# Will this change to a Trainium2 kernel pass its check?

The kernel runs 3 model parts in a row (tinyllama, hgrn, minicpm2) on the 8 cores of one Trainium2 chip. It is written with Tile and Bass and kept as a source tree under src/, which a build step joins into one file. The check builds it, runs it in the instruction-level simulator with the race detector on, and compares the outputs with a reference. The source before the change passes.

## The change

~~~diff
--- a/src/common/arena.py
+++ b/src/common/arena.py
@@ -4,6 +4,7 @@
 from src.common.epochs import INDEX
 ALIGN = 64
 LIMIT = 207 * 1024
+SMALL = 1024
 @dataclass(frozen=True)
 class Buf:
     name: str
@@ -21,18 +22,33 @@
         return INDEX[self.born] <= INDEX[other.dies] and INDEX[other.born] <= INDEX[self.dies]
 def each(name, shape, dtype, born, dies):
     return [Buf(f"{name}{c}", shape, dtype, born, dies) for c in range(COUNT)]
-def pack(bufs):
-    at, placed = {}, []
-    for b in sorted(bufs, key=lambda b: (INDEX[b.born] - INDEX[b.dies], -b.bytes)):
-        taken = sorted((at[p.name], at[p.name] + p.bytes) for p in placed if p.meets(b))
+def fit(order):
+    at, top, placed = {}, 0, []
+    for b in order:
         spot = 0
-        for lo, hi in taken:
+        for lo, hi in sorted((at[p.name], at[p.name] + p.bytes) for p in placed if p.meets(b)):
             if spot + b.bytes <= lo:
                 break
             spot = max(spot, hi)
         at[b.name] = spot
+        top = max(top, spot + b.bytes)
         placed.append(b)
-    top = max(at[b.name] + b.bytes for b in bufs)
+    return at, top
+def pack(bufs, rounds=600):
+    order = sorted(bufs, key=lambda b: (b.bytes < SMALL, INDEX[b.born] - INDEX[b.dies], -b.bytes))
+    large = sum(b.bytes >= SMALL for b in bufs)
+    at, top = fit(order)
+    seed = 1
+    for _ in range(rounds):
+        if top <= LIMIT:
+            break
+        seed = (seed * 1103515245 + 12345) % 2**31
+        i, j = seed // 7 % large, seed // 7919 % large
+        trial = list(order)
+        trial.insert(j, trial.pop(i))
+        found = fit(trial)
+        if found[1] <= top:
+            order, (at, top) = trial, found
     assert top <= LIMIT, f"the plan needs {top} bytes a partition"
     return at
 class Arena:
--- a/src/common/boxes.py
+++ b/src/common/boxes.py
@@ -1,23 +1,21 @@
 from src.common.arena import Buf
-from src.common.chunks import COUNT, HALF, HALVES, WIDTH
+from src.common.chunks import COUNT, HALF, WIDTH
 from src.common.types import BF16, CORES, F32, P
 HID_TILES = 8
 PLAN = [
     *[Buf(f"box{c}{i}", (P, CORES * 2 * WIDTH), BF16, "start", "end") for c in range(COUNT) for i in range(2)],
     *[Buf(f"row_box{c}{i}", (CORES, WIDTH), F32, "start", "end") for c in range(COUNT) for i in range(2)],
-    *[Buf(f"y_box{i}", (HALF, CORES, 2 * P), BF16, "start", "end") for i in range(HALVES)],
     Buf("hid_box", (P, CORES * HID_TILES * WIDTH), BF16, "start", "end"),
 ]
 class Boxes:
     def __init__(self, arena):
         self.wide = [[arena.take(f"box{c}{i}") for i in range(2)] for c in range(COUNT)]
         self.rows = [[arena.take(f"row_box{c}{i}") for i in range(2)] for c in range(COUNT)]
-        self.y = [arena.take(f"y_box{i}") for i in range(HALVES)]
         self.hid = arena.take("hid_box")
         self.turn, self.row_turn = [0] * COUNT, [0] * COUNT
     def all(self):
         pairs = [box for kind in (self.wide, self.rows) for pair in kind for box in pair]
-        return [box[:] for box in (*pairs, *self.y, self.hid)]
+        return [box[:] for box in (*pairs, self.hid)]
     def next(self, c, width=WIDTH, parts=2):
         box = self.wide[c][self.turn[c] % 2]
         self.turn[c] += 1
@@ -26,6 +24,12 @@
         box = self.rows[c][self.row_turn[c] % 2]
         self.row_turn[c] += 1
         return box[:]
+    def outputs(self):
+        n = CORES * 2 * P
+        flat = [self.hid[0:HALF, i * n : (i + 1) * n] for i in range(CORES * HID_TILES * WIDTH // n)]
+        spare, busy = self.wide[0][(self.turn[0] + 1) % 2], self.wide[1][(self.turn[1] + 1) % 2]
+        flat += [spare[0:HALF, 0:n], busy[0:HALF, n // 2 : n + n // 2]]
+        return [x.rearrange("p (r f) -> p r f", r=CORES) for x in flat]
     def hidden(self, first, tiles):
         lo, n = first * CORES * WIDTH, tiles * CORES * WIDTH
         return self.hid[:, lo : lo + n].rearrange("p (r i t) -> p r i t", r=CORES, i=tiles)
--- a/src/common/outputs.py
+++ b/src/common/outputs.py
@@ -1,16 +1,22 @@
+from src.common.arena import each
 from src.common.chunks import HALF, HALVES, WIDTH
 from src.common.types import BF16, P
-def send(kit, c, y, tok, out):
-    nc = kit.nc
-    ps = kit.bank("tr", [HALF, HALVES, 2, P], dtype=BF16)
-    for i in range(HALVES):
-        for j in range(2):
-            nc.tensor.transpose(ps[:, i, j, :], y[:, j, i * HALF : (i + 1) * HALF], kit.consts.ident[:])
-    nc.scalar.copy(tok[:], ps[:].rearrange("p i j f -> p i (j f)"))
-    owners = out.shape[-1] // (2 * P)
-    for i, got in enumerate(kit.boxes.y):
-        kit.line.gather(got[:], tok[:, i, :], "R p f -> S p R f")
+PLAN = [b for layer in range(2) for b in each(f"y_tok{layer}_", (HALF, HALVES, 2 * P), BF16, "h_close", "m_close")]
+class Outputs:
+    def __init__(self, kit):
+        self.kit, self.places = kit, kit.boxes.outputs()
+    def turn(self, layer, c, y):
+        nc = self.kit.nc
+        tok = self.kit.take(f"y_tok{layer}_{c}")
+        ps = self.kit.bank("tr", [HALF, HALVES, 2, P], dtype=BF16)
+        for i in range(HALVES):
+            for j in range(2):
+                nc.tensor.transpose(ps[:, i, j, :], y[:, j, i * HALF : (i + 1) * HALF], self.kit.consts.ident[:])
+        nc.scalar.copy(tok[:], ps[:].rearrange("p i j f -> p i (j f)"))
+        return tok
+    def store(self, c, i, tok, out):
+        got, owners = self.places.pop(0), out.shape[-1] // (2 * P)
+        self.kit.line.gather(got, tok[:, i, :], "R p f -> S p R f")
         lo = c * WIDTH + i * HALF
-        store = nc.sync.dma_start(out=out[lo : lo + HALF, :].rearrange("p (r f) -> p r f", r=owners), in_=got[:, 0:owners, :])
-    return store
+        self.kit.nc.sync.dma_start(out=out[lo : lo + HALF, :].rearrange("p (r f) -> p r f", r=owners), in_=got[:, 0:owners, :])
 
--- a/src/hgrn/close.py
+++ /dev/null
@@ -1,4 +0,0 @@
-from src.common import outputs
-def store(kit, c):
-    return outputs.send(kit, c, kit.kept["h_y"][c], kit.take(f"h_y_tok{c}"), kit.outs[1])
-
--- a/src/hgrn/enter.py
+++ b/src/hgrn/enter.py
@@ -1,17 +1,21 @@
 from src.common import norms
 from src.common.exchange import ROWS
 from src.common.types import ACT
-def run(kit, c):
+def prepare(kit, c):
     nc = kit.nc
     y = kit.kept["t_y"][c]
-    gy, sq, ss = (kit.take(f"h_{name}{c}") for name in ("gy", "sq0", "ss0"))
+    gy, sq = kit.take(f"h_gy{c}"), kit.take(f"h_sq0{c}")
     nc.scalar.activation(sq[:], y[:], ACT.Square)
     for j in range(2):
         nc.vector.tensor_scalar_mul(gy[:, j, :], y[:, j, :], kit.vectors.col("h_g_a", j))
+    kit.kept["h_ready"] = (gy, sq)
+def send(kit, c):
+    (gy, sq), ss = kit.kept.pop("h_ready"), kit.take(f"h_ss0{c}")
     norms.square_sums(kit, [sq[:, j, :] for j in range(2)], ss[:])
     gy_all, ss_all = kit.boxes.next(c), kit.boxes.next_row(c)
+    kit.line.gather(gy_all, gy[:])
+    landed = kit.line.last
     kit.line.gather(ss_all, ss[:], ROWS)
-    kit.line.gather(gy_all, gy[:])
     kit.kept.setdefault("h_in", []).append((gy_all, ss_all))
-    return kit.line.last
+    return landed
 
--- a/src/hgrn/oproj.py
+++ b/src/hgrn/oproj.py
@@ -13,7 +13,7 @@
     got = kit.boxes.next(c)[0:CT]
     kit.line.gather(got, kit.kept["h_mixT"][c][:])
     kit.kept.setdefault("h_mix_all", []).append(got)
-def run(kit, c, after=None):
+def run(kit, c):
     nc = kit.nc
     w, mix, y = kit.kept["h_w_o"], kit.kept["h_mix_all"][c], kit.kept["t_y"][c]
     t = mix.shape[-1]
@@ -25,10 +25,10 @@
         nc.vector.scalar_tensor_tensor(x1[:, j, :], ps[:, j, :], kit.vectors.col("h_b_o", j), y[:, j, :], ALU.add, ALU.add)
         nc.vector.tensor_scalar_mul(gx[:, j, :], x1[:, j, :], kit.vectors.col("h_g_m", j))
     nc.scalar.activation(sq[:], x1[:], ACT.Square)
+    gx_all, ss_all = kit.boxes.next(c), kit.boxes.next_row(c)
+    kit.line.gather(gx_all, gx[:])
     norms.square_sums(kit, [sq[:, j, :] for j in range(2)], ss[:])
-    gx_all, ss_all = kit.boxes.next(c), kit.boxes.next_row(c)
     kit.line.gather(ss_all, ss[:], ROWS)
-    kit.line.gather(gx_all, gx[:], after=after)
     kit.kept.setdefault("h_x1", []).append(x1)
     kit.kept.setdefault("h_feed", []).append((gx_all, ss_all))
 
--- a/src/hgrn/plan.py
+++ b/src/hgrn/plan.py
@@ -9,24 +9,23 @@
     Buf("h_w_o", (CT, 2 * CORES, OWN), BF16, "t_attend", "h_mix"),
     *weights.bufs("h_w_gate", KT, HID, 1, "t_attend", "h_ffn"),
     *weights.bufs("h_w_up", KT, HID, 1, "t_attend", "h_ffn"),
-    *weights.bufs("h_w_down", CORES * len(HID_TILES), OWN, 1, "h_project", "h_ffn"),
+    *weights.bufs("h_w_down", CORES * len(HID_TILES), OWN, 1, "h_project", "h_close"),
     Buf("h_half_bias", (CT, 2), F32, "start", "h_mix"),
-    *each("h_gy", (P, 2, WIDTH), BF16, "t_ffn1", "h_project"),
-    *each("h_sq0", (P, 2, WIDTH), BF16, "t_ffn1", "h_project"),
-    *each("h_ss0", (1, WIDTH), F32, "t_ffn1", "h_project"),
+    *each("h_gy", (P, 2, WIDTH), BF16, "t_ffn1", "h_mix"),
+    *each("h_sq0", (P, 2, WIDTH), BF16, "t_ffn1", "h_mix"),
+    *each("h_ss0", (1, WIDTH), F32, "t_ffn1", "h_mix"),
     *each("h_rstd0_col", (HALF, HALVES), F32, "h_project", "h_mix"),
     *each("h_rstd0", (P, WIDTH), F32, "h_project", "h_mix"),
     *[Buf(f"h_{name}{m}", (CT, 3 if name == "pre" else 1, WIDTH), F32, "h_project", "h_mix") for m in range(2) for name in SCRATCH],
     *[b for m in range(2) for b in each(f"h_trail{m}_", (CT, 1, WIDTH), F32, "h_project", "h_mix")],
     *each("h_mixT", (CT, 2, WIDTH), BF16, "h_project", "h_mix"),
     *each("h_x1", (P, 2, WIDTH), F32, "h_mix", "h_close"),
-    *each("h_sq", (P, 2, WIDTH), BF16, "h_mix", "h_mix"),
+    *each("h_sq", (P, 2, WIDTH), BF16, "h_mix", "h_ffn"),
     *each("h_gx", (P, 2, WIDTH), BF16, "h_mix", "h_ffn"),
     *each("h_ss", (1, WIDTH), F32, "h_mix", "h_ffn"),
     *each("h_rstd_col", (HALF, HALVES), F32, "h_ffn", "h_ffn"),
     *each("h_rstd", (P, WIDTH), F32, "h_ffn", "h_ffn"),
-    *each("h_hid", (P, len(HID_TILES), WIDTH), BF16, "h_ffn", "h_ffn"),
-    *each("h_y", (P, 2, WIDTH), BF16, "h_ffn", "m_ffn"),
-    *each("h_y_tok", (HALF, HALVES, OWN), BF16, "m_attend", "m_ffn"),
+    *each("h_hid", (P, len(HID_TILES), WIDTH), BF16, "h_ffn", "h_close"),
+    *each("h_y", (P, 2, WIDTH), BF16, "h_ffn", "m_close"),
 ]
 
--- a/src/hgrn/project.py
+++ b/src/hgrn/project.py
@@ -16,17 +16,20 @@
     rstd, mixT = kit.take(f"h_rstd0{c}"), kit.take(f"h_mixT{c}")
     factors = norms.Factors(kit, ss_all[0:OWNERS, :], kit.take(f"h_rstd0_col{c}"), rstd, D)
     kit.kept.setdefault("h_mixT", []).append(mixT)
-    return [lambda m=m: tile(kit, c, m, gy_all, factors, mixT) for m in range(2)]
-def tile(kit, c, m, gy_all, factors, mixT):
+    banks = {}
+    out = []
+    for m in range(2):
+        out += [lambda m=m, i=i: group(kit, m, i, gy_all, factors, banks) for i in (2, 1, 0)]
+        out.append(lambda m=m: scan(kit, c, m, [banks.pop((m, i)) for i in range(3)], rstd, mixT))
+    return out
+def group(kit, m, i, gy_all, factors, banks):
     w = kit.kept["h_w_yuf"]
-    ps = [kit.bank("acc", [CT, mixT.shape[-1]]) for _ in range(3)]
-    if m == 0:
+    if m == 0 and i == 2:
         factors.sums()
-    for i in (2, 1, 0):
-        accumulate(kit.nc, ps[i][:], [(w.at(k, i * CH + m * CT, CT), gy_all[:, k // 2, k % 2, :]) for k in range(KT)])
-        if m == 0 and i == 2:
-            factors.spread()
-    scan(kit, c, m, ps, factors.out, mixT)
+    ps = banks[m, i] = kit.bank("acc", [CT, factors.out.shape[-1]])
+    accumulate(kit.nc, ps[:], [(w.at(k, i * CH + m * CT, CT), gy_all[:, k // 2, k % 2, :]) for k in range(KT)])
+    if m == 0 and i == 2:
+        factors.spread()
 def scan(kit, c, m, ps, rstd, mixT):
     nc = kit.nc
     pre, side, keep, lose, feed = (kit.arena.again(f"h_{name}{m}") for name in ("pre", "side", "keep", "lose", "feed"))
--- a/src/minicpm2/attention.py
+++ b/src/minicpm2/attention.py
@@ -1,7 +1,7 @@
 from src.common import softmax
 from src.common.types import BF16, P
 from src.minicpm2.config import E, G, HEADS, PAIRS, PAST, POS_TILES
-def run(kit):
+def scores(kit):
     nc = kit.nc
     qb, kT = kit.kept.pop("m_qb"), kit.kept.pop("m_kT")
     s = kit.bank("wide", [HEADS, 1024])
@@ -17,9 +17,10 @@
         nc.tensor.transpose(ps[:, slot, :], p[:, j * P : (j + 1) * P], kit.consts.ident[0:HEADS, 0:HEADS])
     nc.vector.tensor_copy(pT[:, 0 : POS_TILES + 1, :], ps[:])
     nc.vector.tensor_mul(diag[:, 0, :], kit.consts.ident[0:HEADS, 0:HEADS], p[:, PAST : PAST + 1].to_broadcast([HEADS, HEADS]))
-    mix(kit, pT, diag)
-def mix(kit, pT, diag):
+    kit.kept["m_weights"] = (pT, diag)
+def mix(kit):
     nc = kit.nc
+    pT, diag = kit.kept.pop("m_weights")
     values = kit.kept["m_v_sb"][:].rearrange("p b n -> p (b n)")
     ps = kit.bank("acc", [P, 3, HEADS])
     nc.tensor.matmul(ps[:, 0:2, :], kit.kept["m_v_rep"][:], diag[:], start=True, stop=False)
--- a/src/minicpm2/oproj.py
+++ b/src/minicpm2/oproj.py
@@ -6,7 +6,7 @@
 def loads(kit):
     kit.kept["m_w_o"] = w = kit.take("m_w_o")
     return [whole(w, kit.ins["minicpm2_w_o"].rearrange("(g e) n -> e g n", e=E))]
-def run(kit, after=None):
+def run(kit):
     nc = kit.nc
     w, mix, part, got = kit.kept.pop("m_w_o"), kit.take("m_mix"), kit.take("m_part"), kit.boxes.next(COUNT - 1, B, KT)
     one = kit.bank("acc", [E, B * G])
@@ -16,7 +16,7 @@
     for m in range(KT):
         accumulate(nc, ps[:, m, :], [(w[:, g, m * P : (m + 1) * P], mix[:, :, g]) for g in range(G)])
     nc.scalar.copy(part[:], ps[:])
-    kit.line.gather(got, part[:], after=after)
+    kit.line.gather(got, part[:])
     kit.kept["m_x1"] = x1 = kit.take("m_x1")
     add_parts(kit, got, kit.kept["m_x"], x1[:])
 def add_parts(kit, got, x, out):
--- a/src/minicpm2/plan.py
+++ b/src/minicpm2/plan.py
@@ -7,7 +7,7 @@
 PLAN = [
     *weights.bufs("m_k_sb", B, POS_TILES * E, CACHE_PARTS, "h_project", "h_ffn"),
     Buf("m_v_sb", (P, B, POS_TILES * E), BF16, "h_ffn", "m_attend"),
-    Buf("m_kT", (P, PAIRS, ROW), BF16, "h_ffn", "m_attend"),
+    Buf("m_kT", (P, PAIRS, ROW), BF16, "h_mix", "m_attend"),
     Buf("m_w_once", (P, KT, (G + 2) * E), BF16, "h_mix", "h_ffn"),
     Buf("m_w_qkv", (P, KT, QKV), BF16, "h_ffn", "m_qkv"),
     Buf("m_w_o", (E, G, D), BF16, "h_ffn", "m_mix"),
@@ -17,7 +17,7 @@
     Buf("m_rot", (P, P), BF16, "start", "m_qkv"),
     Buf("m_pick", (P, E), BF16, "start", "m_mix"),
     Buf("m_spread", (B, HEADS), BF16, "start", "m_attend"),
-    Buf("m_qb", (P, (PAIRS + 1) * HEADS), BF16, "h_close", "m_attend"),
+    Buf("m_qb", (P, (PAIRS + 1) * HEADS), BF16, "h_ffn", "m_attend"),
     Buf("m_sq", (P, KT, B), BF16, "m_qkv", "m_ffn"),
     Buf("m_xg", (P, KT, B), F32, "m_qkv", "m_qkv"),
     Buf("m_h", (P, KT, B), BF16, "m_qkv", "m_qkv"),
@@ -30,7 +30,7 @@
     Buf("m_top", (HEADS, 1), F32, "m_attend", "m_attend"),
     Buf("m_sum", (HEADS, 1), F32, "m_attend", "m_attend"),
     Buf("m_pT", (P, POS_TILES + 3, HEADS), BF16, "m_attend", "m_attend"),
-    Buf("m_diag", (HEADS, 2, HEADS), BF16, "h_close", "m_attend"),
+    Buf("m_diag", (HEADS, 2, HEADS), BF16, "h_ffn", "m_attend"),
     Buf("m_halves", (P, HEADS), BF16, "m_attend", "m_mix"),
     Buf("m_mix", (E, B, G), BF16, "m_mix", "m_mix"),
     Buf("m_part", (P, KT, B), BF16, "m_mix", "m_ffn"),
--- a/src/schedule.py
+++ b/src/schedule.py
@@ -1,13 +1,13 @@
-from src.common import boxes, consts, steps, workspace
+from src.common import boxes, consts, outputs, steps, workspace
 from src.common.arena import Arena
 from src.common.banks import Banks
 from src.common.chunks import COUNT
 from src.common.evac import Evac
 from src.common.exchange import Line
 from src.common.kit import Kit
+from src.common.outputs import Outputs
 from src.common.stream import Stream
 from src.common.types import PE
-from src.hgrn import close as h_close
 from src.hgrn import enter as h_enter
 from src.hgrn import ffn as h_ffn
 from src.hgrn import oproj as h_oproj
@@ -23,7 +23,6 @@
 from src.minicpm2 import qkv as m_qkv
 from src.minicpm2 import setup as m_setup
 from src.tinyllama import attention as t_attention
-from src.tinyllama import close as t_close
 from src.tinyllama import embed as t_embed
 from src.tinyllama import ffn as t_ffn
 from src.tinyllama import oproj as t_oproj
@@ -31,7 +30,7 @@
 from src.tinyllama import qkv as t_qkv
 from src.tinyllama import vectors as t_vectors
 def run(tc, ins, outs):
-    plan = [*consts.PLAN, *workspace.PLAN, *boxes.PLAN, *t_plan.PLAN, *h_plan.PLAN, *m_plan.PLAN]
+    plan = [*consts.PLAN, *workspace.PLAN, *boxes.PLAN, *outputs.PLAN, *t_plan.PLAN, *h_plan.PLAN, *m_plan.PLAN]
     with tc.sbuf_pool(name="arena", bufs=1) as sbuf, tc.psum_pool(name="banks", bufs=1) as psum:
         arena = Arena(sbuf, plan)
         mail = boxes.Boxes(arena)
@@ -71,46 +70,54 @@
     for c in range(COUNT):
         mark = t_oproj.run(kit, c)
     push(late[6:] + t_ffn.down_loads(kit), after=mark)
-    steps.run(t_ffn.gate_up(kit, 0).wave_steps(4))
-    second = t_ffn.gate_up(kit, 1)
-    tail = second.steps()
-    steps.run(tail[:1])
+    wave = t_ffn.gate_up(kit, 0).wave_steps(4)
+    steps.run(wave[:1])
     push(h_project.loads(kit) + h_oproj.loads(kit) + h_ffn.loads(kit))
-    steps.run(t_ffn.down(kit, 0))
-    second.hold = h_enter.run(kit, 0)
-    steps.run(tail[1:])
-    push(m_cache.key_loads(kit))
-    steps.run(t_ffn.down(kit, 1))
+    steps.run(wave[1:])
 def second_layer(kit):
     push = kit.stream.push
-    push(h_ffn.down_loads(kit))
+    ahead = t_ffn.gate_up(kit, 1)
+    tail = ahead.steps()
+    steps.run(tail[:1])
+    steps.run(t_ffn.down(kit, 0))
+    h_enter.prepare(kit, 0)
+    steps.run(tail[1:2])
+    ahead.hold = h_enter.send(kit, 0)
+    steps.run(tail[2:])
+    push(h_ffn.down_loads(kit) + m_cache.key_loads(kit) + m_qkv.loads(kit))
     steps.run(h_project.steps(kit, 0))
     h_oproj.send(kit, 0)
-    h_enter.run(kit, 1)
-    stored = t_close.store(kit, 0)
-    h_oproj.run(kit, 0, after=stored)
+    steps.run(t_ffn.down(kit, 1))
+    h_enter.prepare(kit, 1)
+    h_oproj.run(kit, 0)
+    h_enter.send(kit, 1)
+    m_cache.turn_keys(kit, Evac(kit.nc), range(0, 4))
     steps.run(h_project.steps(kit, 1))
     h_oproj.send(kit, 1)
-    push(m_qkv.loads(kit) + m_cache.value_loads(kit))
-    steps.run(h_ffn.gate_up(kit, 0).steps())
-    stored = t_close.store(kit, 1)
-    h_oproj.run(kit, 1)
-    m_cache.turn_keys(kit, Evac(kit.nc))
+    push(m_cache.value_loads(kit))
     m_setup.blanks(kit)
     m_qkv.double(kit)
-    second = h_ffn.gate_up(kit, 1)
-    second.hold = stored
-    steps.run(second.steps())
+    steps.run(h_ffn.gate_up(kit, 0).steps())
+    h_oproj.run(kit, 1)
     steps.run(h_ffn.down(kit, 0))
+    m_cache.turn_keys(kit, Evac(kit.nc), range(4, 12))
+    steps.run(h_ffn.gate_up(kit, 1).steps())
+    push(m_oproj.loads(kit) + m_ffn.loads(kit))
     steps.run(h_ffn.down(kit, 1))
-    push(m_oproj.loads(kit) + m_ffn.loads(kit))
 def third_layer(kit):
     m_qkv.enter(kit)
+    done = Outputs(kit)
+    toks = [[done.turn(layer, c, kit.kept[name][c]) for c in range(COUNT)] for layer, name in enumerate(("t_y", "h_y"))]
     m_qkv.run(kit)
-    m_attention.run(kit)
-    stored = h_close.store(kit, 0)
-    m_oproj.run(kit, after=stored)
+    m_attention.scores(kit)
+    for c in range(COUNT):
+        for i in range(2):
+            done.store(c, i, toks[0][c], kit.outs[0])
+    m_attention.mix(kit)
+    m_oproj.run(kit)
+    for c in range(COUNT):
+        for i in range(2):
+            done.store(c, i, toks[1][c], kit.outs[1])
     m_ffn.run(kit)
-    h_close.store(kit, 1)
     m_close.run(kit)
 
--- a/src/tinyllama/close.py
+++ /dev/null
@@ -1,4 +0,0 @@
-from src.common import outputs
-def store(kit, c):
-    return outputs.send(kit, c, kit.kept["t_y"][c], kit.take(f"t_y_tok{c}"), kit.outs[0])
-
--- a/src/tinyllama/oproj.py
+++ b/src/tinyllama/oproj.py
@@ -29,10 +29,10 @@
     nc.scalar.activation(sq[:], ps[:], ACT.Square)
     for j in range(2):
         nc.vector.tensor_scalar_mul(gx[:, j, :], ps[:, j, :], kit.vectors.col("t_g_m", j))
+    gx_all, ss_all = kit.boxes.next(c), kit.boxes.next_row(c)
+    kit.line.gather(gx_all, gx[:])
     norms.square_sums(kit, [sq[:, j, :] for j in range(2)], ss[:])
-    gx_all, ss_all = kit.boxes.next(c), kit.boxes.next_row(c)
     kit.line.gather(ss_all, ss[:], ROWS)
-    kit.line.gather(gx_all, gx[:])
     kit.kept.setdefault("t_x1", []).append(x1)
     kit.kept.setdefault("t_feed", []).append((gx_all, ss_all))
     return first
--- a/src/tinyllama/plan.py
+++ b/src/tinyllama/plan.py
@@ -35,9 +35,8 @@
     *each("t_rstd", (P, WIDTH), F32, "t_ffn", "t_ffn1"),
     *weights.bufs("t_w_gate", KT, HID, GU_PARTS, "start", "t_ffn1"),
     *weights.bufs("t_w_up", KT, HID, GU_PARTS, "start", "t_ffn1"),
-    *weights.bufs("t_w_down", CORES * len(HID_TILES), OWN, 2, "start", "t_ffn1"),
-    *each("t_hid", (P, len(HID_TILES), WIDTH), BF16, "t_ffn", "t_ffn1"),
-    *each("t_y", (P, 2, WIDTH), BF16, "t_ffn1", "h_mix"),
-    *each("t_y_tok", (HALF, HALVES, OWN), BF16, "h_project", "h_mix"),
+    *weights.bufs("t_w_down", CORES * len(HID_TILES), OWN, 2, "start", "h_project"),
+    *each("t_hid", (P, len(HID_TILES), WIDTH), BF16, "t_ffn", "h_project"),
+    *each("t_y", (P, 2, WIDTH), BF16, "t_ffn", "m_close"),
 ]
 
~~~

## Review

The diff moves the value set on ahead.hold from before tail[1:] to after tail[1:2], and splits wave_steps into wave[:1] and wave[1:]. Which lines define hold, wave_steps, steps, last and after, and which lines read them?

~~~text
$ grep -rnE 'hold|wave_steps|def steps|\.last|after=|def gather|def down|def gate_up' src
src/minicpm2/ffn.py:42:def down(kit, w_down, hid):
src/minicpm2/oproj.py:9:def run(kit, after=None):
src/minicpm2/oproj.py:19:    kit.line.gather(got, part[:], after=after)
src/schedule.py:73:    push(late[6:] + t_ffn.down_loads(kit), after=mark)
src/schedule.py:74:    steps.run(t_ffn.gate_up(kit, 0).wave_steps(4))
src/schedule.py:80:    second.hold = h_enter.run(kit, 0)
src/schedule.py:91:    h_oproj.run(kit, 0, after=stored)
src/schedule.py:102:    second.hold = stored
src/schedule.py:112:    m_oproj.run(kit, after=stored)
src/common/stream.py:14:    def push(self, loads, after=None):
src/common/exchange.py:13:    def gather(self, dst, src, pattern=SPREAD, after=None):
src/common/exchange.py:17:            self.tc.add_manual_dep(self.cc.last_trigger.ins, after.ins.name, SYNC, reason="the receivers' buffer is free by then")
src/common/exchange.py:18:        self.last = self.cc.wait_inc(sem, inc, acquire=[dst])
src/common/glu.py:7:        self.box, self.hold = box, None
src/common/glu.py:8:    def steps(self):
src/common/glu.py:10:    def wave_steps(self, parts):
src/common/glu.py:44:            self.kit.line.gather(self.box[:, :, i - 1 : i + 1, :], self.hid[:, i - 1 : i + 1, :], after=self.hold)
src/common/glu.py:48:    def steps(self):
src/tinyllama/ffn.py:9:def down_loads(kit):
src/tinyllama/ffn.py:18:def gate_up(kit, c):
src/tinyllama/ffn.py:28:def down(kit, c):
src/hgrn/project.py:14:def steps(kit, c):
src/hgrn/enter.py:16:    return kit.line.last
src/hgrn/ffn.py:9:def down_loads(kit):
src/hgrn/ffn.py:13:def gate_up(kit, c):
src/hgrn/ffn.py:21:def down(kit, c):
src/hgrn/oproj.py:16:def run(kit, c, after=None):
src/hgrn/oproj.py:31:    kit.line.gather(gx_all, gx[:], after=after)
~~~

The grep answered where hold is set and read: src/common/glu.py line 7 sets it to None and line 44 passes it as after; wave_steps is at line 10. What does each step contain, and in which step is line 44 reached relative to the point where the new schedule sets ahead.hold?

~~~text
$ cat -n src/common/glu.py | sed -n '1,64p'
1	from src.common import norms
2	from src.common.matmul import accumulate
3	from src.common.types import ACT, P
4	class GateUp:
5	    def __init__(self, kit, feed, weights, tiles, factors, hid, box):
6	        self.kit, self.feed, self.weights, self.tiles, self.factors, self.hid = kit, feed, weights, tiles, factors, hid
7	        self.box, self.hold = box, None
8	    def steps(self):
9	        return [lambda i=i: self.tile(i) for i in range(len(self.tiles))]
10	    def wave_steps(self, parts):
11	        return [*[lambda n=n: self.wave(n, parts) for n in range(parts)], self.settle]
12	    def wave(self, n, parts):
13	        nc, t = self.kit.nc, self.hid.shape[-1]
14	        if n == 0:
15	            self.banks = [self.kit.bank("acc", [P, 2, t]) for _ in self.tiles]
16	            self.factors.sums()
17	        lo, hi = len(self.feed) * n // parts, len(self.feed) * (n + 1) // parts
18	        for ps, (first, m) in zip(self.banks, self.tiles):
19	            for at, (k, rows, x) in enumerate(self.feed[lo:hi], lo):
20	                for half, w in enumerate(self.weights):
21	                    nc.tensor.matmul(ps[0:m, half, :], w.at(k, first, m, rows), x, start=at == half == 0, stop=at == len(self.feed) - 1, skip_group_check=True)
22	        if n == 0:
23	            self.factors.spread()
24	    def settle(self):
25	        for i, ps in enumerate(self.banks):
26	            self.leave(i, ps)
27	    def tile(self, i):
28	        nc, (lo, m), t = self.kit.nc, self.tiles[i], self.hid.shape[-1]
29	        if i == 0:
30	            self.factors.sums()
31	        ps = self.kit.bank("acc", [P, 2, t])
32	        for half, w in enumerate(self.weights):
33	            accumulate(nc, ps[0:m, half, :], [(w.at(k, lo, m, rows), x) for k, rows, x in self.feed])
34	        if i == 0:
35	            self.factors.spread()
36	        self.leave(i, ps)
37	    def leave(self, i, ps):
38	        nc, m, t = self.kit.nc, self.tiles[i][1], self.hid.shape[-1]
39	        both, act = self.kit.glu_work(i)
40	        nc.vector.tensor_mul(both[0:m], ps[0:m], self.factors.out[0:m].unsqueeze(1).to_broadcast([m, 2, t]))
41	        nc.scalar.activation(act[0:m], both[0:m, 0, :], ACT.Silu)
42	        nc.vector.tensor_mul(self.hid[0:m, i, :], act[0:m], both[0:m, 1, :])
43	        if i % 2:
44	            self.kit.line.gather(self.box[:, :, i - 1 : i + 1, :], self.hid[:, i - 1 : i + 1, :], after=self.hold)
45	class Down:
46	    def __init__(self, kit, box, w_down, tiles, x1, out):
47	        self.kit, self.box, self.w, self.tiles, self.x1, self.out = kit, box, w_down, tiles, x1, out
48	    def steps(self):
49	        pairs = range(0, len(self.tiles), 2)
50	        return [*[lambda i=i: self.pair(i) for i in pairs], self.leave]
51	    def pair(self, first):
52	        nc, t, last = self.kit.nc, self.out.shape[-1], len(self.tiles)
53	        if first == 0:
54	            self.ps = self.kit.bank("acc", [P, 2, t])
55	        for r in range(self.box.shape[1]):
56	            for i in range(first, min(first + 2, last)):
57	                m = self.tiles[i][1]
58	                for j in range(2):
59	                    begin, end = first == r == i == j == 0, r == self.box.shape[1] - 1 and i == last - 1
60	                    lhsT = self.w.at(r * last + i, j * P, P, m)
61	                    nc.tensor.matmul(self.ps[:, j, :], lhsT, self.box[0:m, r, i, :], start=begin, stop=end, skip_group_check=True)
62	    def leave(self):
63	        self.kit.nc.vector.tensor_add(self.out, self.ps[:], self.x1)
~~~

In glu.py line 43 the tile with index 1 reaches the gather of line 44, so under the new order tail[1:2] sends while hold is still None from line 7; the old order set hold before tail[1:]. The earlier grep puts the t_ffn functions in src/tinyllama/ffn.py: which hid_box range do gate_up(kit, 0), gate_up(kit, 1) and down(kit, 0) use?

~~~text
$ cat -n src/tinyllama/ffn.py | sed -n '1,45p'
1	from src.common import glu, norms
2	from src.common.stream import Load
3	from src.common.types import CORES, P
4	from src.common.weights import Weights, rows, zipped
5	from src.tinyllama.config import D, GU_PARTS, HID_TILES, KT
6	def loads(kit):
7	    kit.kept["t_w_gu"] = pair = [Weights(kit, f"t_w_{name}", KT, GU_PARTS) for name in ("gate", "up")]
8	    return zipped(*[w.loads((0, rows(kit.ins[f"tinyllama_w_{name}"]))) for w, name in zip(pair, ("gate", "up"))])
9	def down_loads(kit):
10	    kit.kept["t_w_down"] = w = Weights(kit, "t_w_down", CORES * len(HID_TILES), 2)
11	    src = kit.ins["tinyllama_w_down"].rearrange("(r n) f -> n r f", r=CORES)
12	    out = []
13	    for part, tile in enumerate(w.tiles):
14	        by_core = tile[:].rearrange("p (r i) f -> p r i f", i=len(HID_TILES))
15	        cores = slice(part * CORES // 2, (part + 1) * CORES // 2)
16	        out.append(Load(tile, tuple((by_core[0:m, :, i, :], src[lo : lo + m, cores]) for i, (lo, m) in enumerate(HID_TILES))))
17	    return out
18	def gate_up(kit, c):
19	    gx_all, ss_all = kit.kept["t_feed"][c]
20	    rstd, hid = kit.take(f"t_rstd{c}"), kit.take(f"t_hid{c}")
21	    last, m = len(HID_TILES) - 1, HID_TILES[-1][1]
22	    kit.nc.gpsimd.memset(hid[m:P, last, :], 0.0)
23	    factors = norms.Factors(kit, ss_all, kit.take(f"t_rstd_col{c}"), rstd, D)
24	    feed = [(2 * r + j, P, gx_all[:, r, j, :]) for r in range(CORES) for j in range(2)]
25	    return glu.GateUp(kit, feed, kit.kept["t_w_gu"], HID_TILES, factors, hid, box(kit))
26	def box(kit):
27	    return kit.boxes.hidden(0, len(HID_TILES))
28	def down(kit, c):
29	    y = kit.take(f"t_y{c}")
30	    kit.kept.setdefault("t_y", []).append(y)
31	    return glu.Down(kit, box(kit), kit.kept["t_w_down"], HID_TILES, kit.kept["t_x1"][c][:], y[:]).steps()
~~~

The earlier grep placed gather at src/common/exchange.py line 13 with the manual dependence at line 17. Which semaphores, receiver buffers and acquire rules does gather use, so that it can be told what protects a receiver's box when after is None?

~~~text
$ cat -n src/common/exchange.py | sed -n '1,50p'
1	from src.common.stream import SYNC
2	from src.common.types import CORES
3	CHIP = [list(range(CORES))]
4	MOVES = 48
5	SPREAD = "R p j t -> S p R j t"
6	ROWS = "R p t -> S (R p) t"
7	class Line:
8	    def __init__(self, tc, boxes):
9	        self.tc = tc
10	        with tc.collective(replica_groups=CHIP, shared_outs=boxes, sems=MOVES, stream="line") as self.cc:
11	            self.cc.wait_entry_barrier(synchronizes=boxes)
12	            self.free = list(self.cc.sems)
13	    def gather(self, dst, src, pattern=SPREAD, after=None):
14	        sem = self.free.pop(0)
15	        inc = self.cc.remote_dma_broadcast_einops(dst, src, remote_sem=sem, repeat=pattern)
16	        if after is not None:
17	            self.tc.add_manual_dep(self.cc.last_trigger.ins, after.ins.name, SYNC, reason="the receivers' buffer is free by then")
18	        self.last = self.cc.wait_inc(sem, inc, acquire=[dst])
~~~

Lines 25-31 of src/tinyllama/ffn.py give both chunks the same box, hidden(0, len(HID_TILES)), and exchange.py line 17 adds the manual dependence of the trigger only when after is set. Hazard one: the tile-1 gather of chunk 1 overwrites a box that a slower core still reads in down(0). Where does the library define the broadcast, shared_outs, wait_inc and the remote race check that could supply another order?

~~~text
$ grep -rnE 'def remote_dma_broadcast_einops|def wait_inc|shared_outs|last_trigger|def wait_entry_barrier|RaceDetector|race_detect|happens.before' lib/concourse
(library or docs, not printed)
~~~

The lib grep was cut at 40 of 183 lines; line 75 of race_detector.pyi names a sender clock, and no line of tile.py was shown. Which lines in docs describe shared_outs, receivers' buffers and how a sender is ordered with receivers' reads?

~~~text
$ grep -rnE 'shared_outs|last_trigger|acquire=|sender.{0,40}(clock|receiver)|receiver.{0,60}(read|free|reuse|buffer)' docs
(library or docs, not printed)
~~~

The docs grep pointed to line 87 of docs/trainium-docs/programming-models/02-tile.md, which deals with writes by other cores into a tile; it did not say what shared_outs orders. What do the lines around it say a sender must wait for before it overwrites a box on a receiver?

~~~text
$ cat -n docs/trainium-docs/programming-models/02-tile.md | sed -n '70,125p'
(library or docs, not printed)
~~~

Line 87 of 02-tile.md, on pools that reuse bytes, counts writes by other cores into a tile among the users that Tile does not see; it does not say that shared_outs holds a later send until other cores have read. Which lines of the Tile library describe shared_outs and the wait of a send for readers of its destination?

~~~text
$ grep -rnE shared_outs lib/concourse/tile.py
(library or docs, not printed)
~~~

The grep pointed to lib/concourse/tile.py, with hits between lines 671 and 2528, among them sends at 1035-1076; it did not itself state the ordering rule. What do the lines from 655 state of a second send into the same shared buffer and of peers that still read it?

~~~text
$ cat -n lib/concourse/tile.py | sed -n '640,716p'
(library or docs, not printed)
~~~

Lines 640-716 of tile.py name an entry barrier and the triggers of sends; they did not state whether a second send waits for peers reading the destination. The earlier grep listed lines 1035 and 1072-1077 for sends into dst. What does the send there attach: an order with local accesses, or with those of receivers?

~~~text
$ cat -n lib/concourse/tile.py | sed -n '1026,1100p'
(library or docs, not printed)
~~~

Those tile.py lines show remote_dma_transfer_table; the broadcast that gather calls is not among them. Hazard two: the new output sends use hid_box and wide boxes, which h_ffn.down or add_parts may still read. From the diff's hid_box and gather names: which lines in src send, take boxes, and set HID_TILES and WIDTH?

~~~text
$ grep -rnE 'HID_TILES =|hidden\(|gather\(|boxes\.next|^WIDTH|^COUNT|^HALF|^HALVES|def box|COUNT, HALF.*=' src
src/minicpm2/config.py:13:HID_TILES = 4
src/minicpm2/ffn.py:44:    last, got = kit.take("m_last"), kit.boxes.next(0, B, KT)
src/minicpm2/ffn.py:49:    kit.line.gather(got, last[:])
src/minicpm2/qkv.py:23:    x = kit.boxes.next(COUNT - 1, B)
src/minicpm2/qkv.py:24:    kit.line.gather(x, kit.kept["h_y"][COUNT - 1][:, :, WIDTH - B : WIDTH])
src/minicpm2/oproj.py:11:    w, mix, part, got = kit.kept.pop("m_w_o"), kit.take("m_mix"), kit.take("m_part"), kit.boxes.next(COUNT - 1, B, KT)
src/minicpm2/oproj.py:19:    kit.line.gather(got, part[:], after=after)
src/common/outputs.py:12:        kit.line.gather(got[:], tok[:, i, :], "R p f -> S p R f")
src/common/chunks.py:2:COUNT = 2
src/common/chunks.py:3:WIDTH = TOKENS // COUNT
src/common/chunks.py:4:HALF = 96
src/common/chunks.py:5:HALVES = WIDTH // HALF
src/common/boxes.py:4:HID_TILES = 8
src/common/boxes.py:29:    def hidden(self, first, tiles):
src/common/exchange.py:13:    def gather(self, dst, src, pattern=SPREAD, after=None):
src/common/glu.py:44:            self.kit.line.gather(self.box[:, :, i - 1 : i + 1, :], self.hid[:, i - 1 : i + 1, :], after=self.hold)
src/tinyllama/config.py:8:HID_TILES = ((0, 128), (128, 128), (256, 128), (384, 128), (512, 128), (640, 64))
src/tinyllama/ffn.py:26:def box(kit):
src/tinyllama/ffn.py:27:    return kit.boxes.hidden(0, len(HID_TILES))
src/tinyllama/oproj.py:15:    got = kit.boxes.next(c)
src/tinyllama/oproj.py:16:    kit.line.gather(got, kit.kept["t_mixT"][c][:])
src/tinyllama/oproj.py:33:    gx_all, ss_all = kit.boxes.next(c), kit.boxes.next_row(c)
src/tinyllama/oproj.py:34:    kit.line.gather(ss_all, ss[:], ROWS)
src/tinyllama/oproj.py:35:    kit.line.gather(gx_all, gx[:])
src/hgrn/config.py:9:HID_TILES = tuple((i * 128, 128) for i in range(4))
src/hgrn/enter.py:12:    gy_all, ss_all = kit.boxes.next(c), kit.boxes.next_row(c)
src/hgrn/enter.py:13:    kit.line.gather(ss_all, ss[:], ROWS)
src/hgrn/enter.py:14:    kit.line.gather(gy_all, gy[:])
src/hgrn/ffn.py:19:def box(kit, c):
src/hgrn/ffn.py:20:    return kit.boxes.hidden(c * len(HID_TILES), len(HID_TILES))
src/hgrn/oproj.py:13:    got = kit.boxes.next(c)[0:CT]
src/hgrn/oproj.py:14:    kit.line.gather(got, kit.kept["h_mixT"][c][:])
src/hgrn/oproj.py:29:    gx_all, ss_all = kit.boxes.next(c), kit.boxes.next_row(c)
src/hgrn/oproj.py:30:    kit.line.gather(ss_all, ss[:], ROWS)
src/hgrn/oproj.py:31:    kit.line.gather(gx_all, gx[:], after=after)
~~~

The grep gave tinyllama HID_TILES six entries and hgrn two separate box ranges of four; it showed senders, not readers of the output boxes, so hazard two remains open. Line 75 of race_detector.pyi, from the earlier lib grep, names a sender clock. Does the detector order a remote write against a receiver's reads by the sender's clock?

~~~text
$ cat -n lib/concourse/race_detector.pyi | sed -n '66,145p'
(library or docs, not printed)
~~~

Lines 73-79 of race_detector.pyi show that a remote DMA carries its sender's engine clock to the receiving cores, so the check can likely see a missing cross-core order; those lines did not give the full rule. Hazard one stands on glu.py and tinyllama/ffn.py. Hazard two, the output boxes, and the size of the new arena plan remain open. Does the changed kernel hit a data race?

## Verdict

1. The change runs t_ffn.gate_up(kit, 1) as tail[:1], down(kit, 0), h_enter.prepare, tail[1:2], and then sets ahead.hold from h_enter.send. 2. tinyllama/ffn.py lines 26-31 give both chunks hidden(0, 6), so chunk 1 overwrites the box that chunk 0's down reads (glu.py line 61). 3. Before, schedule.py line 80 set hold ahead of tail[1:]. The gy gather needs y of chunk 0, so its wait showed that each core had finished down(0); exchange.py line 17 tied the send to it. 4. Now tile 1 meets glu.py line 43 and sends tiles 0 and 1 at line 44 with hold None (line 7). The new prepare contains no gather. A fast core can write hid_box while a slow one still reads tiles 0 and 1 in pair(0). This weighs most and should fire. 5. hgrn/ffn.py line 20 uses separate ranges per chunk; the order of its sends after t_ffn.down(1) likely runs through the gy and mixT gathers, but is not closed by read lines. 6. Still open: Outputs sends t_y into hid_box with no after argument, where a peer may still read in h_ffn.down(1), likely a second race; and whether the repacked arena fits LIMIT, and bank order. Those are weighed as less likely to stop the build first.

Forecast: data race.

## The check

~~~text
tile_stack_tinyllama_hgrn_minicpm2.py: 46 modules, 1431 lines
E   concourse.bass_interp.WorkerRaceCondition: Worker process crashed during simulation: 3 (exit code 1), 4 (exit code 1), 5 (exit code 1), 7 (exit code 1), 8 (exit code 1)
E   Worker 3 raised bass_rust.RaceCondition: Multi-core race on hid_box_108: prior op issued by core 2, current op issued by core 4 (detected on core 2)
E   WRITE(hid_box_108) without proper synchronization with prior op READ(hid_box_108) which is core 2 PE instruction #1075, but this WRITE is only synchronized with core 2 PE instructions through #973.
E   Prior Instruction I-1120 :  PE Matmult out=[dt.float32@acc64_1102_set+192:[[384, 128], [1, 192]]] in=[dt.bfloat16@hid_box_108_set+4608:[[12288, 128], [1, 192]], dt.bfloat16@t_w_down.1_757_set+128:[[6144, 128], [1, 128]]] start_tensor_calc=False stop_tensor_calc=False tile_size=(128, 128) tile_position=(0, 0) ldweights=False  layer=timed_kernel
E   Current Instruction I-1243 :  PL RemoteDMABroadcastHostgenTriggerAnt wait:S[DVE_88]>=113 out=[dt.bfloat16@hid_box_108_set:[[12288, 128], [1152, 8], [1, 384]]] in=[dt.bfloat16@t_hid1_1051_set:[[1152, 128], [1, 384]]] contiguous_bytes=768 remote_sem=134 remote_sem_name=collective_9_88 local_sem_update=SyncUpdate(sync_type='semaphore', id=196, ant_name='DMAHOSTGEN2_88', update_mode='sem-add-imm', update_value=16, update_reg=None) src_stride_d=0 src_stride_i=262144 src_stride_j=0 dst_stride_s=2304 dst_stride_i=262144 dst_stride_j=0 dim_i=128 dim_j=1 dst_shared=False cce=0 cce_dtype=0 replica_group_size=8 port_peer_only=False  layer=timed_kernel
E   Prior READ AP: PhysicalAccessPattern(ap=[[12288, 128], [1, 192]], offset=4608, dtype=dt.bfloat16, dynamic_ap_info=None, memref='hid_box_108', memsetref='hid_box_108_set', shape_register=None, bass_ap=None)
E   Current WRITE AP: PhysicalAccessPattern(ap=[[12288, 128], [1, 384]], offset=4608, dtype=dt.bfloat16, dynamic_ap_info=None, memref='hid_box_108', memsetref='hid_box_108_set', shape_register=None, bass_ap=None)
E   Shadow view of prior READ:996
E   Shadow view of current WRITE:918
E   Prior Instruction Traceback:
E     File "test_sim_stack_tinyllama_hgrn_minicpm2.py", line 1161, in test_tile_stack_tinyllama_hgrn_minicpm2
E       _rtest()
E     File "test_sim_stack_tinyllama_hgrn_minicpm2.py", line 867, in test_tile_stack_tinyllama_hgrn_minicpm2
E       _ret = tile_stack_tinyllama_hgrn_minicpm2_kernel(tc, ins, outs)
E     File "src/main.py:8, in tile_stack_tinyllama_hgrn_minicpm2_kernel
E       schedule__run(tc, ins, outs)
E     File "src/schedule.py:41, in schedule__run
E       schedule__second_layer(kit)
E     File "src/schedule.py:82, in schedule__second_layer
E       common_steps__run(tinyllama_ffn__down(kit, 0))
E     File "src/common/steps.py:3, in common_steps__run
E       step()
E     File "src/common/glu.py:50, in <lambda>
E       return [*[lambda i=i: self.pair(i) for i in pairs], self.leave]
E     File "src/common/glu.py:61, in pair
E       nc.tensor.matmul(self.ps[:, j, :], lhsT, self.box[0:m, r, i, :], start=begin, stop=end, skip_group_check=True)
E   Current Instruction Traceback:
E     File "test_sim_stack_tinyllama_hgrn_minicpm2.py", line 1161, in test_tile_stack_tinyllama_hgrn_minicpm2
E       _rtest()
E     File "test_sim_stack_tinyllama_hgrn_minicpm2.py", line 867, in test_tile_stack_tinyllama_hgrn_minicpm2
E       _ret = tile_stack_tinyllama_hgrn_minicpm2_kernel(tc, ins, outs)
E     File "src/main.py:8, in tile_stack_tinyllama_hgrn_minicpm2_kernel
E       schedule__run(tc, ins, outs)
E     File "src/schedule.py:41, in schedule__run
E       schedule__second_layer(kit)
E     File "src/schedule.py:84, in schedule__second_layer
E       common_steps__run(tail[1:2])
E     File "src/common/steps.py:3, in common_steps__run
E       step()
E     File "src/common/glu.py:9, in <lambda>
...
E       trigger = self.tc.nc.gpsimd.remote_dma_broadcast_einops(
E     File "concourse/bass.py", line 830, in remote_dma_broadcast_einops
E   (The other workers' errors are in this exception's `raised`, and on stderr.)
1 failed
~~~

## Finding the cause

The run answered with a race on hid_box_108: core 2 reads in down(kit, 0), core 4 writes from tail[1:2], as predicted. Whether the other crashed workers met the same race is not in the shown text. Which prior and current instructions and kernel lines does the whole log name?

~~~text
$ grep -rnE 'raised bass_rust|prior op issued|WRITE\(|READ\(|src/schedule.py:|current op|raise [A-Z]|RaceCondition' check.log
31:bass_rust.RaceCondition: Multi-core race on hid_box_108: prior op issued by core 4, current op issued by core 7 (detected on core 4)
105:bass_rust.RaceCondition: Multi-core race on hid_box_108: prior op issued by core 6, current op issued by core 4 (detected on core 6)
179:bass_rust.RaceCondition: Multi-core race on hid_box_108: prior op issued by core 7, current op issued by core 4 (detected on core 7)
253:bass_rust.RaceCondition: Multi-core race on hid_box_108: prior op issued by core 3, current op issued by core 4 (detected on core 3)
327:bass_rust.RaceCondition: Multi-core race on hid_box_108: prior op issued by core 2, current op issued by core 4 (detected on core 2)
399:E   concourse.bass_interp.WorkerRaceCondition: Worker process crashed during simulation: 3 (exit code 1), 4 (exit code 1), 5 (exit code 1), 7 (exit code 1), 8 (exit code 1)
400:E   Worker 3 raised bass_rust.RaceCondition: Multi-core race on hid_box_108: prior op issued by core 2, current op issued by core 4 (detected on core 2)
401:E   WRITE(hid_box_108) without proper synchronization with prior op READ(hid_box_108) which is core 2 PE instruction #1075, but this WRITE is only synchronized with core 2 PE instructions through #973.
419:E     File "src/schedule.py:41, in schedule__run
421:E     File "src/schedule.py:82, in schedule__second_layer
438:E     File "src/schedule.py:41, in schedule__run
440:E     File "src/schedule.py:84, in schedule__second_layer
~~~

The failing lines are in second_layer of the changed schedule, where tail[1:2] stands on line 84. Which order of sends follows there, so that the new place of ahead.hold can be chosen without holding back a send that a later step needs?

~~~text
$ cat -n src/schedule.py | sed -n '66,125p'
66	    t_attention.mix(kit, 1)
67	    t_oproj.send(kit, 0)
68	    t_attention.mix(kit, 2)
69	    t_oproj.send(kit, 1)
70	    for c in range(COUNT):
71	        mark = t_oproj.run(kit, c)
72	    push(late[6:] + t_ffn.down_loads(kit), after=mark)
73	    wave = t_ffn.gate_up(kit, 0).wave_steps(4)
74	    steps.run(wave[:1])
75	    push(h_project.loads(kit) + h_oproj.loads(kit) + h_ffn.loads(kit))
76	    steps.run(wave[1:])
77	def second_layer(kit):
78	    push = kit.stream.push
79	    ahead = t_ffn.gate_up(kit, 1)
80	    tail = ahead.steps()
81	    steps.run(tail[:1])
82	    steps.run(t_ffn.down(kit, 0))
83	    h_enter.prepare(kit, 0)
84	    steps.run(tail[1:2])
85	    ahead.hold = h_enter.send(kit, 0)
86	    steps.run(tail[2:])
87	    push(h_ffn.down_loads(kit) + m_cache.key_loads(kit) + m_qkv.loads(kit))
88	    steps.run(h_project.steps(kit, 0))
89	    h_oproj.send(kit, 0)
90	    steps.run(t_ffn.down(kit, 1))
91	    h_enter.prepare(kit, 1)
92	    h_oproj.run(kit, 0)
93	    h_enter.send(kit, 1)
94	    m_cache.turn_keys(kit, Evac(kit.nc), range(0, 4))
95	    steps.run(h_project.steps(kit, 1))
96	    h_oproj.send(kit, 1)
97	    push(m_cache.value_loads(kit))
98	    m_setup.blanks(kit)
99	    m_qkv.double(kit)
100	    steps.run(h_ffn.gate_up(kit, 0).steps())
101	    h_oproj.run(kit, 1)
102	    steps.run(h_ffn.down(kit, 0))
103	    m_cache.turn_keys(kit, Evac(kit.nc), range(4, 12))
104	    steps.run(h_ffn.gate_up(kit, 1).steps())
105	    push(m_oproj.loads(kit) + m_ffn.loads(kit))
106	    steps.run(h_ffn.down(kit, 1))
107	def third_layer(kit):
108	    m_qkv.enter(kit)
109	    done = Outputs(kit)
110	    toks = [[done.turn(layer, c, kit.kept[name][c]) for c in range(COUNT)] for layer, name in enumerate(("t_y", "h_y"))]
111	    m_qkv.run(kit)
112	    m_attention.scores(kit)
113	    for c in range(COUNT):
114	        for i in range(2):
115	            done.store(c, i, toks[0][c], kit.outs[0])
116	    m_attention.mix(kit)
117	    m_oproj.run(kit)
118	    for c in range(COUNT):
119	        for i in range(2):
120	            done.store(c, i, toks[1][c], kit.outs[1])
121	    m_ffn.run(kit)
122	    m_close.run(kit)
~~~

The diff for src/hgrn/enter.py splits run into prepare and send, with landed taken after the gy gather. Does every wait that ahead.hold could name lie in send, and does send depend on anything that tail[1:2] produces?

~~~text
$ cat -n src/hgrn/enter.py | sed -n '1,25p'
1	from src.common import norms
2	from src.common.exchange import ROWS
3	from src.common.types import ACT
4	def prepare(kit, c):
5	    nc = kit.nc
6	    y = kit.kept["t_y"][c]
7	    gy, sq = kit.take(f"h_gy{c}"), kit.take(f"h_sq0{c}")
8	    nc.scalar.activation(sq[:], y[:], ACT.Square)
9	    for j in range(2):
10	        nc.vector.tensor_scalar_mul(gy[:, j, :], y[:, j, :], kit.vectors.col("h_g_a", j))
11	    kit.kept["h_ready"] = (gy, sq)
12	def send(kit, c):
13	    (gy, sq), ss = kit.kept.pop("h_ready"), kit.take(f"h_ss0{c}")
14	    norms.square_sums(kit, [sq[:, j, :] for j in range(2)], ss[:])
15	    gy_all, ss_all = kit.boxes.next(c), kit.boxes.next_row(c)
16	    kit.line.gather(gy_all, gy[:])
17	    landed = kit.line.last
18	    kit.line.gather(ss_all, ss[:], ROWS)
19	    kit.kept.setdefault("h_in", []).append((gy_all, ss_all))
20	    return landed
~~~

enter.py lines 12-20 show that send depends on prepare and nothing of tail[1:2], and the gy gather, whose wait send returns, reads gy, which prepare computes from y at line 10. Five workers in check.log report a race on hid_box_108; the listing shows the pair of lines 82 and 84 for worker 3. Hazard two of the forecast is still open: which lines of src/minicpm2/qkv.py order the output sends after h_ffn.down(kit, 1) on other cores?

~~~text
$ grep -rnE . src/minicpm2/qkv.py
1:from src.common import norms
2:from src.common.chunks import COUNT, WIDTH
3:from src.common.matmul import accumulate
4:from src.common.stream import Load
5:from src.common.types import ACT, P
6:from src.common.weights import rows
7:from src.minicpm2.config import B, D, E, G, KT, OWNERS, PAIRS, PAST, SCALE
8:Q, K = G * 2 * E, 2 * E
9:def loads(kit):
10:    kit.kept["m_w_once"] = once = kit.take("m_w_once")
11:    q, k, v = (rows(kit.ins[f"minicpm2_w_{name}"]) for name in "qkv")
12:    n = G * E
13:    return [Load(once, ((once[:, :, 0:n], q), (once[:, :, n : n + E], k), (once[:, :, n + E :], v)))]
14:def double(kit):
15:    once, w = kit.kept.pop("m_w_once"), kit.take("m_w_qkv")
16:    heads = once[:, :, 0 : (G + 1) * E].rearrange("p k (g e) -> p k g e", e=E)
17:    twice = w[:, :, 0 : Q + K].rearrange("p k (g d e) -> p k g d e", g=G + 1, d=2)
18:    for d in range(2):
19:        kit.nc.gpsimd.tensor_copy(twice[:, :, :, d, :], heads)
20:    kit.nc.gpsimd.tensor_copy(w[:, :, Q + K :], once[:, :, (G + 1) * E :])
21:    kit.kept["m_w_qkv"] = w
22:def enter(kit):
23:    x = kit.boxes.next(COUNT - 1, B)
24:    kit.line.gather(x, kit.kept["h_y"][COUNT - 1][:, :, WIDTH - B : WIDTH])
25:    kit.kept["m_x"] = x[:, 0:OWNERS].rearrange("p r j t -> p (r j) t")
26:def run(kit):
27:    nc = kit.nc
28:    x, w = kit.kept["m_x"], kit.kept.pop("m_w_qkv")
29:    rot = kit.kept["m_mats"][0]
30:    sq, xg, h, rstd = (kit.take(f"m_{name}") for name in ("sq", "xg", "h", "rstd"))
31:    nc.scalar.activation(sq[:], x, ACT.Square)
32:    ps = kit.bank("acc", [B, 1])
33:    accumulate(nc, ps[:], [(sq[:, k, :], kit.consts.ones_col[:]) for k in range(KT)])
34:    nc.vector.tensor_mul(xg[:], x, kit.vectors.cols_of("m_g_a", KT).unsqueeze(2).to_broadcast([P, KT, B]))
35:    col = kit.take("m_rstd_col")
36:    norms.finish(kit, col[:], ps[:], 1.0 / D)
37:    norms.spread(kit, col[:], rstd[:])
38:    nc.vector.tensor_mul(h[:], xg[:], rstd[:].unsqueeze(1).to_broadcast([P, KT, B]))
39:    raw, turned = kit.take("m_raw"), kit.bank("acc", [P, G + 1, B])
40:    ps = kit.bank("acc", [P, G + 1, B])
(65 lines in all)
~~~

Line 24 of qkv.py sends x before the output sends, and no line printed there ties those sends to x's arrival. The arrival wait itself might: exchange.py line 18 announces it by wait_inc with acquire. At which line of lib/concourse/tile.py does wait_inc begin, and which later instructions does its text list?

~~~text
$ grep -rnE 'def wait_inc|executes nothing|block_collective=False|later send|next send|later trigger|arrivals' lib/concourse/tile.py
(library or docs, not printed)
~~~

The grep pointed to wait_inc at lib/concourse/tile.py line 727, with further hits at lines 741-775; line 746 is on what the marker executes and line 775 mentions later sends. Which later sends and accesses does that text place behind an arrival, given that the output sends have no after argument?

~~~text
$ cat -n lib/concourse/tile.py | sed -n '726,790p'
(library or docs, not printed)
~~~

The text of wait_inc lists several accesses and instructions that wait for arrivals; whether one of these waits orders the output sends was not settled, so these stay unproved. The failure that was printed is the tail[1:2] send. With ahead.hold set ahead of tail[1:2], does the check pass, or does another race appear?

The detector names hid_box_108: core 2 reads it in PE instruction #1075, a matmul of glu.py line 61 traced from down(kit, 0) at schedule.py line 82, while core 4's broadcast from tail[1:2] at line 84 writes the same offset 4608, ordered after core 2's PE only through #973. Both chunks use hidden(0, 6). Tile 1 sends its pair at glu.py line 44 with hold still None, because the change sets ahead.hold at line 85, after tail[1:2]. Core 4's own down(0) does not show that core 2's has ended. The gy gather in h_enter.send does: gy is computed from y of chunk 0, so its arrival from each core follows that core's down(0). The send of tiles 0 and 1 lost that wait.

~~~diff
--- a/src/schedule.py
+++ b/src/schedule.py
@@ -81,9 +81,8 @@
     steps.run(tail[:1])
     steps.run(t_ffn.down(kit, 0))
     h_enter.prepare(kit, 0)
-    steps.run(tail[1:2])
     ahead.hold = h_enter.send(kit, 0)
-    steps.run(tail[2:])
+    steps.run(tail[1:])
     push(h_ffn.down_loads(kit) + m_cache.key_loads(kit) + m_qkv.loads(kit))
     steps.run(h_project.steps(kit, 0))
     h_oproj.send(kit, 0)
~~~

The race on hid_box between lines 82 and 84 should disappear, because the first pair of chunk 1 now waits for the gy arrivals. The check likely passes; the remaining risk is a race of the output sends with h_ffn.down(kit, 1), which no read line has closed.

~~~text
tile_stack_tinyllama_hgrn_minicpm2.py: 46 modules, 1430 lines
Relative error of output 0 in the simulator: 4.725e-03
Relative error of output 1 in the simulator: 6.317e-03
Relative error of output 2 in the simulator: 6.108e-03
1 passed
~~~

The fix was run again with one part left out at a time (lines of the changed kernel):
- src/schedule.py:84: needed; without it: E   concourse.bass_interp.WorkerRaceCondition: Worker process crashed during simulation: 1 (exit code 1), 2 (exit code 1), 3 (exit code 1), 4 (exit code 1), 5 (exit code 1), 6 (exit code 1), 7 (exit c
- src/schedule.py:86: needed; without it: E   AssertionError: relative error 2.785493e-01 > 2e-2 in output 0

## Why

In src/tinyllama/ffn.py both chunks use hidden(0, 6) of hid_box. The change ran tail[1:2] before setting ahead.hold, so tile 1 of chunk 1 sent its pair at src/common/glu.py line 44 with hold still None. The detector raised RaceCondition: core 4's broadcast wrote bytes that core 2's PE read in down(kit, 0) as #1075, while the write was ordered only through #973. With all of tail[1:] behind h_enter.send the check passed. That patch put the gy and row sends and the hold ahead of the pair together, and the runs do not separate them.

In these runs, sending chunk 1's first pair into the shared box with hold unset raced with another core's down(kit, 0), while setting hold from h_enter first, as the original source did, passed.

Read before the verdict: src/common/glu.py:1-64, src/tinyllama/ffn.py:1-45, src/common/exchange.py:1-50, docs/trainium-docs/programming-models/02-tile.md:70-125, lib/concourse/tile.py:640-716, lib/concourse/tile.py:1026-1100, lib/concourse/race_detector.pyi:66-145.
